# Will this change to a Trainium2 kernel pass its check?

The kernel runs 3 model parts in a row (gpt2xl, stablelm, starcoder3) on the 8 cores of one Trainium2 chip. It is written with Tile and Bass and kept as a source tree under src/, which a build step joins into one file. The check builds it, runs it in the instruction-level simulator with the race detector on, and compares the outputs with a reference. The source before the change passes.

## The change

~~~diff
--- a/src/common/norm.py
+++ b/src/common/norm.py
@@ -28,11 +28,13 @@
     s.last(m.pool, mv, m.minus_half)
     return root, mark
 def centred(m, s, line, out, src, mv, *ready):
+    if line is m.pool:
+        line.settle()
     line.wait(*ready)
     if line is m.act:
         inst = m.nc.scalar.activation(out, src, ACT.Identity, bias=mv[:, 3:4], scale=mv[:, 2:3])
     else:
-        inst = m.nc.vector.tensor_scalar(out, src, mv[:, 0:1], mv[:, 2:3], ALU.subtract, ALU.mult)
+        inst = line.e.tensor_scalar(out, src, mv[:, 0:1], mv[:, 2:3], ALU.subtract, ALU.mult)
     mark = line.tick(inst)
     s.last(line, out, src, mv)
     return mark
--- a/src/gpt2xl/front.py
+++ b/src/gpt2xl/front.py
@@ -31,7 +31,7 @@
             b = int(step[1:] or 0)
             if step[0] == "S":
                 scaled[b] = norm1.statistics(m, s, b, x[b], centred.get(b - 2))
-                if b == 5:
+                if b == 6:
                     pads.attention(m, s)
                     pads.head24(m, s)
                     pads.later(m, s)
@@ -39,7 +39,7 @@
                 g_a = g_a or consts.turned(m, s, m.stage1, m.cols1, 0, 26, m.bank[4])
                 centred[b] = norm1.centre(m, s, b, scaled[b], xhat_free.get(b - 3))
                 if b == 5:
-                    loads.out(m, s, centred[5])
+                    loads.out(m, s, centred[4], centred[5])
                     loads.mlp(m, s)
             elif step == "T6":
                 turned[b] = head24.turn(m, s, centred[b], m.xhat[0][0:96, :], m.bank[0:2], g_a)
--- a/src/gpt2xl/norm1.py
+++ b/src/gpt2xl/norm1.py
@@ -8,7 +8,8 @@
     return norm.scales(m, s, mv, c.EPS, norm.stats(m, s, x, c.CHUNKS, st, mv, (loaded, mv_free)), bias=False)[0]
 def centre(m, s, b, scaled, xhat_free):
     x, _, mv, xhat = tiles(m, b)
-    return norm.centred(m, s, m.dve, xhat, x, mv, scaled, xhat_free)
+    line = m.pool if b in (1, 3, 5) else m.dve
+    return norm.centred(m, s, line, xhat, x, mv, scaled, xhat_free)
 def columns(m, gain, bias):
     return [lambda k, r, at=at: m.cols1[0:r, at + k:at + k + 1] for at in (gain, bias)]
 def turn(m, s, b, mark, cols):
--- a/src/schedule.py
+++ b/src/schedule.py
@@ -92,6 +92,7 @@
     with section(m, "finish_b") as s:
         finish.run(m, s, (2, 3, 4, 5), m.bank[0:4], c1.CHUNKS)
     exchanges.send_y0(m, x, 1)
+def stablelm_rest(m):
     with section(m, "hidden_b") as s:
         names = ((m.w3[:, :, 0:384], "w_q"), (m.w3[:, :, 384:416], "w_k"), (m.w3[:, :, 416:448], "w_v"))
         weights(m, s, [(t, "starcoder3_" + name) for t, name in names])
@@ -117,6 +118,7 @@
             down2.short_chunks(m, s, n, m.bank[4 + 2 * n:6 + 2 * n])
     down2.scatter(m, x, 1)
 def starcoder3(m, x):
+    stablelm_rest(m)
     stablelm_down(m, x)
     with section(m, "project3") as s:
         warm.keep(m, s, m.bank[7], 8)
--- a/src/starcoder3/plan.py
+++ b/src/starcoder3/plan.py
@@ -15,14 +15,14 @@
     m.xhat3 = p("xhat3", "D", 14336, [24, 2048])
     m.y3 = p("y3", "D", 0, [24, 384])
     m.x3own = p("x3own", "D", 1024, [24, 384])
-    m.q3low = p("q3low", "H", 0, [24, 448], F32)
-    m.y3low = p("y3low", "H", 1792, [24, 384], F32)
+    m.q3low = p("q3low", "H", 3712, [24, 448], F32)
+    m.y3low = p("y3low", "H", 3712, [24, 384], F32)
     m.mixc = p("mixc", "D", 18432, [128, 24, 24])
     m.h3T = [p(f"h3T{i}", "G", 8192 + 768 * i, [128, n, 24]) for i, n in enumerate((16, 8))]
     m.q3 = p("q3", "B", 0, [24, 448], F32)
-    m.q72 = p("q72", "B", 1792, [72, 128], F32)
-    m.kn = p("kn", "B", 2304, [3, 256], F32)
-    m.vn = p("vn", "B", 3328, [3, 256], F32)
+    m.q72 = p("q72", "H", 0, [72, 128], F32)
+    m.kn = p("kn", "H", 512, [3, 256], F32)
+    m.vn = p("vn", "H", 1536, [3, 256], F32)
     m.vnb = p("vnb", "B", 4352, [3, 256])
     m.turn = [p(f"turn{i}", "B", 4864 + 512 * i, [72, 128], F32) for i in range(2)]
     m.turn += [p(f"turn{i}", "D", i * 1024, [3, 256], F32) for i in (2, 3)]
@@ -39,7 +39,7 @@
     m.pnew = p("pnew", "G", 1600, [3, 72])
     m.mixT3 = p("mixT3", "G", 1792, [128, 72])
     m.rs = p("rs", "G", 1984, [128, 72], F32)
-    m.mixall = p("mixall", "G", 2304, [128, 8, 72])
+    m.mixall = p("mixall", "H", 2560, [128, 8, 72])
     m.b3w = p("b3w", "F", 17792, [24, 448])
     m.gained3 = p("gained3", "D", 4096, [128, c.KT, 24], F32)
     m.mv3 = p("mv3", "K", 2272, [24, 4], F32)
~~~

## Review

The diff moves the pads step in src/gpt2xl/front.py from b == 5 to b == 6, adds centred[4] to loads.out, and moves odd centres to m.pool. This read asks in which order the S, C and T steps run there, and what stands before and after the pads and the loads.

~~~text
$ cat -n src/gpt2xl/front.py | sed -n '1,70p'
1	from src.common import consts, warm
2	from src.common.lines import section
3	from src.gpt2xl import config as c
4	from src.gpt2xl import head24, loads, norm1, pads, qkv, vectors
5	ORDER = ("S0 S1 C0 S2 T0 C1 S3 T1 V0 C2 S4 T2 v0 V1 C3 S5 T3 v1 V2 C4 A0 v2 T4 C5 S6 A1 T5 C6 A2 T6 "
6	         "V3 v3 L V4 v4 B0 l V5 v5 B1 B2").split()
7	def start(m):
8	    m.pid = m.nc.sync.partition_id()
9	    with section(m, "start") as s:
10	        for b in range(3):
11	            loads.x(m, s, b, by=m.act)
12	def run(m):
13	    with section(m, "front") as s:
14	        x = [None] * 3
15	        w = {"V": loads.v(m, s)}
16	        x.append(loads.x(m, s, 3))
17	        bv = vectors.of_values(m, s)
18	        x.append(loads.x(m, s, 4))
19	        w["0"] = loads.qk(m, s, 0)
20	        x.append(loads.x(m, s, 5))
21	        stage = vectors.of_heads(m, s)
22	        w["1"], w["2"] = loads.qk(m, s, 1), loads.qk(m, s, 2)
23	        w24, owned, b24 = loads.head24(m, s)
24	        x.append(owned)
25	        tables = head24.load_tables(m, s)
26	        loads.bias_out(m, s)
27	        vectors.rest(m, s)
28	        g_a = None
29	        scaled, centred, turned, xhat_free, leave, used, cols = {}, {}, {}, {}, {}, 0, None
30	        for step in ORDER:
31	            b = int(step[1:] or 0)
32	            if step[0] == "S":
33	                scaled[b] = norm1.statistics(m, s, b, x[b], centred.get(b - 2))
34	                if b == 5:
35	                    pads.attention(m, s)
36	                    pads.head24(m, s)
37	                    pads.later(m, s)
38	            elif step[0] == "C":
39	                g_a = g_a or consts.turned(m, s, m.stage1, m.cols1, 0, 26, m.bank[4])
40	                centred[b] = norm1.centre(m, s, b, scaled[b], xhat_free.get(b - 3))
41	                if b == 5:
42	                    loads.out(m, s, centred[5])
43	                    loads.mlp(m, s)
44	            elif step == "T6":
45	                turned[b] = head24.turn(m, s, centred[b], m.xhat[0][0:96, :], m.bank[0:2], g_a)
46	            elif step[0] == "T":
47	                turned[b], xhat_free[b] = norm1.turn(m, s, b, centred[b], g_a)
48	                if b == 0:
49	                    warm.keep(m, s, m.bank[7], 5)
50	            elif step[0] == "v":
51	                leave[b](bv)
52	            else:
53	                bank, used = m.bank[4 + used % 4], used + 1
54	                if step[0] == "V":
55	                    leave[b] = qkv.values(m, s, b, bank, w["V"], *turned[b])
56	                elif step == "L":
57	                    qkv24 = head24.project(m, s, bank, b24, w24, *turned[6])
58	                elif step == "l":
59	                    head24.split(m, s, bank, qkv24)
60	                else:
61	                    cols = cols or consts.turned(m, s, m.stage1b, m.cols1, 26, 3, bank, stage)
62	                    half = int(step[0] == "B")
63	                    ready = [mark for i in range(3) for mark in turned[3 * half + i]]
64	                    qkv.heads(m, s, b, half, bank, cols, w[step[1]], *ready)
65	        head24.masks(m, s, tables)
~~~

ORDER at src/gpt2xl/front.py:5-6 runs C5 before S6, so loads.out and loads.mlp (lines 41-43) now stand before the three pads functions (lines 34-37), which formerly ran at S5. This read, following the name pads there, asks on which lines the pads run, what they write, and which marks they leave.

~~~text
$ cat -n src/gpt2xl/pads.py | sed -n '1,60p'
1	from src.gpt2xl import config as c
2	def first(m):
3	    for t in (*m.wqk, m.wv, m.w24, *m.hT, m.hTown):
4	        m.nc.gpsimd.memset(t[64:128, 12, :], 0.0)
5	def attention(m, s):
6	    g = m.nc.gpsimd
7	    m.pool.settle()
8	    for t in (*m.QT, *m.KTr):
9	        m.pool.tick(g.memset(t[64:128, :, :], 0.0))
10	    m.pool.settle()
11	    for t in m.KTr:
12	        m.pool.tick(g.memset(t[64:65, :, :], 1.0))
13	    m.pool.settle()
14	    m.pool.tick(g.memset(m.V[:, :, :, 64:65], 1.0))
15	    s.last(m.pool, m.V, *m.QT, *m.KTr)
16	def head24(m, s):
17	    g = m.nc.gpsimd
18	    m.pool.settle()
19	    for t in (m.K24, m.qT24):
20	        m.pool.tick(g.memset(t[64:128], 0.0))
21	    m.pool.settle()
22	    m.pool.tick(g.memset(m.K24[64:65, :, :], 1.0))
23	    m.pool.settle()
24	    m.pool.tick(g.memset(m.V24[:, :, 64:65], 1.0))
25	    s.last(m.pool, m.K24, m.qT24, m.V24)
26	def later(m, s):
27	    m.pool.settle()
28	    for t in (m.wo, m.wup):
29	        m.pool.tick(m.nc.gpsimd.memset(t[64:128, 12, :], 0.0))
30	    s.last(m.pool, m.wo, m.wup)
31	def repeated(m, s):
32	    m.pool.settle()
33	    src = m.wup[:, :, 768:800].unsqueeze(2).to_broadcast([128, c.KT, 4, 32])
34	    m.pool.tick(m.nc.gpsimd.tensor_copy(m.wup6.rearrange("p k (g n) -> p k g n", g=4), src))
35	    s.last(m.pool, m.wup, m.wup6)
~~~

The pads run on gpsimd through m.pool with settle, tick and s.last, and src/gpt2xl/pads.py:27-30 writes rows 64:128 of chunk 12 of wo and wup after a settle, without a wait on another line's mark. This read, from the import at src/gpt2xl/front.py:2, asks what settle, tick, wait and last do in src/common/lines.py.

~~~text
$ cat -n src/common/lines.py | sed -n '1,80p'
1	from contextlib import contextmanager
2	class Line:
3	    def __init__(self, m, name, engine, step=1):
4	        self.name, self.e, self.sem, self.step = name, engine, m.tc.alloc_semaphore("line_" + name), step
5	        self.n, self.seen, self.part = 0, {}, None
6	    def tick(self, inst):
7	        inst.then_inc(self.sem, self.step)
8	        self.n += self.step
9	        return self, self.n, self.part
10	    def wait(self, *marks):
11	        for mark in marks:
12	            if mark is None or mark[2] != self.part or self.seen.get(mark[0].name, 0) >= mark[1]:
13	                continue
14	            self.seen[mark[0].name] = mark[1]
15	            self.e.wait_ge(mark[0].sem, mark[1])
16	    def mark(self):
17	        return self, self.n, self.part
18	    def settle(self):
19	        self.wait(self.mark())
20	class Section:
21	    def __init__(self, m, serial):
22	        self.m, self.ends, self.serial = m, {}, serial
23	    def last(self, line, *tensors):
24	        for t in tensors:
25	            name = t.tensor.name
26	            self.ends.setdefault(name, [self.m.arena.whole[name], {}])[1][line.name] = (line, line.n)
27	    def fill(self, done):
28	        for t, by in self.ends.values():
29	            for line, n in by.values():
30	                done.setdefault((line.sem, n), []).append(t)
31	        for line in self.m.lines:
32	            if line.n:
33	                done.setdefault((line.sem, line.n), [])
34	@contextmanager
35	def section(m, name):
36	    done, s = {}, Section(m, m.sections)
37	    m.sections += 1
38	    for line in m.lines:
39	        line.n, line.seen, line.part = 0, {}, s.serial
40	    with m.tc.tile_critical(name=name, done=done):
41	        yield s
42	        s.fill(done)
43	def make(m):
44	    nc = m.nc
45	    m.sections = 0
46	    m.pe, m.act, m.dve, m.pool, m.sp = (
47	        Line(m, n, e) for n, e in (("pe", nc.tensor), ("act", nc.scalar), ("dve", nc.vector), ("pool", nc.gpsimd), ("sp", nc.sync)))
48	    m.lines = [m.pe, m.act, m.dve, m.pool, m.sp]
~~~

src/common/lines.py:10-19 shows that a wait compares one line's count, skips marks already seen, and that settle waits for the line's own last tick. This read, from the diff's hunk in src/common/norm.py, asks which line computes the statistics and scales, and which marks guard mv and src against the centre now on m.pool.

~~~text
$ cat -n src/common/norm.py | sed -n '1,60p'
1	from concourse import mybir
2	ALU = mybir.AluOpType
3	ACT = mybir.ActivationFunctionType
4	def stats(m, s, src, chunks, st, mv, ready, again=0):
5	    nc, n = m.nc, len(chunks)
6	    m.dve.wait(*ready)
7	    for i, (a, size) in enumerate(chunks):
8	        mark = m.dve.tick(nc.vector.bn_stats(st[:, i, :], src[:, a:a + size]))
9	    return aggregate(m, s, st, mv, n, mark, again)
10	def aggregate(m, s, st, mv, n, mark, again=0):
11	    nc = m.nc
12	    m.dve.wait(mark)
13	    if again:
14	        m.dve.wait(m.dve.tick(nc.vector.tensor_copy(st[:, n:n + again, :], st[:, 0:again, :])))
15	    mark = m.dve.tick(nc.vector.bn_aggr(mv[:, 0:2], st[:, 0:n + again, :]))
16	    s.last(m.dve, st, mv)
17	    return mark
18	def scales(m, s, mv, eps, mark, bias=True):
19	    g, lo, n = m.nc.gpsimd, mv.start_partition(), mv.shape[0]
20	    m.dve.wait(mark)
21	    m.pool.wait(m.dve.tick(m.nc.vector.tensor_scalar(mv[:, 1:2], mv[:, 1:2], eps, None, ALU.add)))
22	    m.pool.settle()
23	    root = m.pool.tick(g.tensor_tensor(mv[:, 2:3], mv[:, 1:2], m.minus_half[lo:lo + n, :], ALU.pow))
24	    s.last(m.dve, mv)
25	    if bias:
26	        m.pool.wait(root)
27	        mark = m.pool.tick(g.tensor_scalar(mv[:, 3:4], mv[:, 0:1], mv[:, 2:3], -1.0, ALU.mult, ALU.mult))
28	    s.last(m.pool, mv, m.minus_half)
29	    return root, mark
30	def centred(m, s, line, out, src, mv, *ready):
31	    line.wait(*ready)
32	    if line is m.act:
33	        inst = m.nc.scalar.activation(out, src, ACT.Identity, bias=mv[:, 3:4], scale=mv[:, 2:3])
34	    else:
35	        inst = m.nc.vector.tensor_scalar(out, src, mv[:, 0:1], mv[:, 2:3], ALU.subtract, ALU.mult)
36	    mark = line.tick(inst)
37	    s.last(line, out, src, mv)
38	    return mark
~~~

The same lines.py result leaves open which tiles the centre touches. This read, from the diff's hunk in src/gpt2xl/norm1.py, asks how tiles(m, b) maps b onto mv, st and xhat buffers, and which marks turn hands back as xhat_free.

~~~text
$ cat -n src/gpt2xl/norm1.py | sed -n '1,40p'
1	from src.common import flip, norm
2	from src.gpt2xl import config as c
3	def tiles(m, b):
4	    n = c.ROWS if b == 6 else 128
5	    return m.xown if b == 6 else m.xt[b], m.st[b % 2][0:n, :, :], m.mv[b % 2][0:n, :], m.xhat[b % 3][0:n, :]
6	def statistics(m, s, b, loaded, mv_free):
7	    x, st, mv, _ = tiles(m, b)
8	    return norm.scales(m, s, mv, c.EPS, norm.stats(m, s, x, c.CHUNKS, st, mv, (loaded, mv_free)), bias=False)[0]
9	def centre(m, s, b, scaled, xhat_free):
10	    x, _, mv, xhat = tiles(m, b)
11	    return norm.centred(m, s, m.dve, xhat, x, mv, scaled, xhat_free)
12	def columns(m, gain, bias):
13	    return [lambda k, r, at=at: m.cols1[0:r, at + k:at + k + 1] for at in (gain, bias)]
14	def turn(m, s, b, mark, cols):
15	    banks = [m.bank[2 * (b % 2)], m.bank[2 * (b % 2) + 1]]
16	    tiles = [(128 * k, c.krows(k)) for k in range(c.KT)]
17	    ps = flip.transposes(m, s, m.xhat[b % 3], tiles, banks, 8, mark)
18	    gains, biases = columns(m, 0, 13)
19	    at = 128 * (b % 3)
20	    dst = lambda k: m.hT[b // 3][0:c.krows(k), k, at:at + 128]
21	    return flip.scaled(m, s, ps, dst, gains, biases, cols, first=m.act), ps[-1][1]
~~~

Norm.py:4-38, norm1.py:3-11 and front.py:33 and 40 show mv[b % 2] guarded by centred[b - 2], xhat[b % 3] by xhat_free, and the pool waiting for DVE's aggregate before the centre. Open hazards: pads against A0's writes, wo/wup loads against x, H tiles sharing bytes, and hidden_b's move. This read asks what src/schedule.py places around its two hunks.

~~~text
$ cat -n src/schedule.py | sed -n '72,150p'
72	    low, high = m.bank[0:4], m.bank[4:8]
73	    for b in range(3):
74	        block(m, x, b, (high, low)[b % 2])
75	    centred = {}
76	    def sums(s):
77	        mark = finish.run(m, s, (0, 1), low, c2.STATS, enter2.statistics(m, s))
78	        centred[0] = enter2.centre(m, s, mark)
79	    block(m, x, 3, low, sums)
80	    with section(m, "turn2") as s:
81	        enter2.turn(m, s, centred[0], m.bank[0])
82	    enter2.gather(m, x)
83	    enter3.gather_residual(m, x)
84	    exchanges.send_y0(m, x, 0)
85	    block(m, x, 4, high)
86	    exchanges.store_y0(m, 0)
87	    block(m, x, 5, low)
88	def stablelm_up(m, x):
89	    with section(m, "hidden_a") as s:
90	        for f in range(3):
91	            hidden2.run(m, s, f, m.bank[4 + 2 * (f % 2):6 + 2 * (f % 2)])
92	    with section(m, "finish_b") as s:
93	        finish.run(m, s, (2, 3, 4, 5), m.bank[0:4], c1.CHUNKS)
94	    exchanges.send_y0(m, x, 1)
95	    with section(m, "hidden_b") as s:
96	        names = ((m.w3[:, :, 0:384], "w_q"), (m.w3[:, :, 384:416], "w_k"), (m.w3[:, :, 416:448], "w_v"))
97	        weights(m, s, [(t, "starcoder3_" + name) for t, name in names])
98	        wide = lambda name: m.ins["starcoder3_" + name][None, :].partition_broadcast(24)
99	        m.stream.load(s, m.b3w, [(m.b3w[:, a:a + n], wide(name)) for a, name, n in ((0, "b_q", 384), (384, "b_k", 32), (416, "b_v", 32))])
100	        m.stream.load(s, m.bo3w, [(m.bo3w, wide("b_o"))])
101	        for f in range(3, c2.FT):
102	            hidden2.run(m, s, f, m.bank[4 + 2 * (f % 2):6 + 2 * (f % 2)])
103	        down2.pad(m, s)
104	def stablelm_down(m, x):
105	    for n in range(4):
106	        with section(m, f"down2_{n}") as s:
107	            if not n:
108	                weights(m, s, [(m.wo3, "starcoder3_w_o")])
109	            down2.chunk(m, s, n, m.bank[n])
110	        if n % 2:
111	            enter3.gather_parts(m, x, n // 2)
112	    down2.scatter(m, x, 0)
113	    with section(m, "down2_4") as s:
114	        m.act.tick(m.nc.scalar.activation(m.warm, m.minus_half, mybir.ActivationFunctionType.Exp))
115	        s.last(m.act, m.warm, m.minus_half)
116	        for n in range(2):
117	            down2.short_chunks(m, s, n, m.bank[4 + 2 * n:6 + 2 * n])
118	    down2.scatter(m, x, 1)
119	def starcoder3(m, x):
120	    stablelm_down(m, x)
121	    with section(m, "project3") as s:
122	        warm.keep(m, s, m.bank[7], 8)
123	        ready = enter3.centre(m, s, enter3.rows(m, s, m.bank[0:4]))
124	        warm.keep(m, s, m.bank[7], 6)
125	        h3 = enter3.turn(m, s, ready, m.bank[0])
126	        warm.keep(m, s, m.bank[7], 5)
127	        project3.run(m, s, h3, m.bank[1])
128	    project3.scatter(m, x)
129	    with section(m, "finish2") as s:
130	        for n in range(2):
131	            down2.finish(m, s, n, m.bank[2 + 2 * n:4 + 2 * n])
132	    down2.send(m, x)
133	    with section(m, "scores3") as s:
134	        past, new = m.bank[1:3], m.bank[3]
135	        turned = rotary3.key(m, s)
136	        views, marks = scores3.past_scores(m, s, rotary3.query(m, s, m.bank[0]), past)
137	        new_mark = scores3.new_scores(m, s, rotary3.key_columns(m, s, m.bank[4], turned), new)
138	        m.sp.wait(new_mark)
139	    exchanges.store_y0(m, 1)
140	    with section(m, "values3") as s:
141	        mark = scores3.minus_max(m, s, views, marks, new_mark, new, past, m.bank[0])
142	        marks = scores3.exponentials(m, s, views, mark, new, past)
143	        values3.run(m, s, marks, m.bank[4], m.bank[5])
144	        warm.keep(m, s, m.bank[7], 12)
145	    values3.gather(m, x)
146	    with section(m, "output3") as s:
147	        m.sp.wait(output3.run(m, s, m.bank[6]))
148	    down2.store(m)
149	    output3.send(m, x)
150	def phase(m, sems, outs, *stages):
~~~

The norm.py and norm1.py lines leave open what the moved pads and the loads touch. This grep asks where QT, KTr, wo, wup and the tiles q3low, y3low, q72, kn, vn, mixall are placed, written and read in src.

~~~text
$ grep -rnE 'm\.(QT|KTr|wo|wup|q3low|y3low|q72|kn|vn|mixall)\b' src
src/starcoder3/output.py:6:        src = m.mixall.rearrange("p c (g t x) -> p g x c t", g=2, t=3)[:, g]
src/starcoder3/output.py:8:    s.last(m.dve, m.mixall, m.mixc)
src/starcoder3/output.py:12:    gemm.summed(m, s, m.y3, low, high, m.y3low, mark, bank)
src/starcoder3/values.py:26:    x.gather(m.mixall, m.mixT3, "R p n -> S p R n")
src/starcoder3/project.py:6:    gemm.summed(m, s, m.q3, low, high, m.q3low, mark, bank)
src/starcoder3/project.py:8:    x.scatter(m.q72, m.q3[:, 0:384].rearrange("t (h e) -> t h e", h=3), "R (S t) h e -> S (R t h) e")
src/starcoder3/project.py:9:    x.scatter(m.kn, m.q3[:, 384:416], "R (S t) n -> S t (R n)")
src/starcoder3/project.py:10:    x.scatter(m.vn, m.q3[:, 416:448], "R (S t) n -> S t (R n)")
src/starcoder3/plan.py:18:    m.q3low = p("q3low", "H", 0, [24, 448], F32)
src/starcoder3/plan.py:19:    m.y3low = p("y3low", "H", 1792, [24, 384], F32)
src/starcoder3/plan.py:23:    m.q72 = p("q72", "B", 1792, [72, 128], F32)
src/starcoder3/plan.py:24:    m.kn = p("kn", "B", 2304, [3, 256], F32)
src/starcoder3/plan.py:25:    m.vn = p("vn", "B", 3328, [3, 256], F32)
src/starcoder3/plan.py:42:    m.mixall = p("mixall", "G", 2304, [128, 8, 72])
src/starcoder3/rotary.py:17:    q = turned(m, s, m.dve, halves(m.qr), halves(m.q72), 72, m.turn[0:2])
src/starcoder3/rotary.py:30:    m.pool.tick(m.nc.gpsimd.tensor_copy(m.vnb, m.vn))
src/starcoder3/rotary.py:31:    s.last(m.pool, m.vnb, m.vn)
src/starcoder3/rotary.py:32:    return turned(m, s, m.pool, halves(m.kr), halves(m.kn), 3, m.turn[2:4])
src/schedule.py:166:    phase(m, 13, [*m.p16, *m.p8, *m.recv2, m.q72, m.kn, m.vn, m.mixall, m.y1all, m.y2], starcoder3)
src/gpt2xl/project.py:27:        pairs = [(m.mixT[:, k, :], m.wo[:, k, a:a + size]) for k in range(c.KT)]
src/gpt2xl/plan.py:20:    m.QT = [p(f"QT{h}", "G", 2304 * h, [128, c.SLOTS, c.HALF]) for h in range(2)]
src/gpt2xl/plan.py:21:    m.KTr = [p(f"KTr{h}", "G", 4608 + 2304 * h, [128, c.SLOTS, c.HALF]) for h in range(2)]
src/gpt2xl/plan.py:27:    m.wo = p("wo", "A", 0, [128, c.KT, c.D])
src/gpt2xl/plan.py:28:    m.wup = p("wup", "B", 0, [128, c.KT, c.FF])
src/gpt2xl/up.py:10:        w = m.wup[:, :, 128 * f:128 * f + 128] if f < 6 else m.wup6
src/gpt2xl/pads.py:8:    for t in (*m.QT, *m.KTr):
src/gpt2xl/pads.py:11:    for t in m.KTr:
src/gpt2xl/pads.py:15:    s.last(m.pool, m.V, *m.QT, *m.KTr)
src/gpt2xl/pads.py:28:    for t in (m.wo, m.wup):
src/gpt2xl/pads.py:30:    s.last(m.pool, m.wo, m.wup)
src/gpt2xl/pads.py:33:    src = m.wup[:, :, 768:800].unsqueeze(2).to_broadcast([128, c.KT, 4, 32])
src/gpt2xl/pads.py:35:    s.last(m.pool, m.wup, m.wup6)
src/gpt2xl/scores.py:19:        inst = nc.tensor.matmul(bank.f32[:, 0:n], m.QT[half][:, slot, 128 * i:128 * i + 128], m.KTr[kh][:, slot, 0:n], start=True, stop=not last)
src/gpt2xl/scores.py:26:        s.last(m.pe, bank.f32, m.QT[half], m.KTr[kh], m.ident, m.mask_qk)
src/gpt2xl/scores.py:41:    mark = m.act.tick(nc.scalar.copy(m.QT[half][64:65, slot, :], ps))
src/gpt2xl/scores.py:44:    s.last(m.act, bank.f32, m.QT[half])
src/gpt2xl/scores.py:55:        inst = nc.tensor.matmul(bank.f32[:, lo:c.HALF], m.KTr[j // 3][:, slot, 128 * (j % 3):128 * (j % 3) + 128],
src/gpt2xl/scores.py:56:                                m.QT[half][:, slot, lo:c.HALF], start=True, stop=d < 0)
src/gpt2xl/scores.py:62:        s.last(m.pe, bank.f32, m.KTr[j // 3], m.QT[half], m.ident, m.mask_kq)
src/gpt2xl/loads.py:25:    m.stream.load(s, m.wo, tiled(m.wo, m.ins["gpt2xl_w_o"]), *after)
(42 lines in all)
~~~

The grep shows q72, kn, vn and mixall as receivers of scatter or gather (project.py:8-10, values.py:26), listed in phase 13 at src/schedule.py:166; hidden_b (lines 95-103) therefore may move across a phase boundary. This read asks what phase does with that list, and which stage closed the phase before.

~~~text
$ cat -n src/schedule.py | sed -n '150,185p'
150	def phase(m, sems, outs, *stages):
151	    with exchange.opened(m, outs, sems) as cc:
152	        x = exchange.Phase(m, cc)
153	        for stage in stages:
154	            stage(m, x)
155	        assert x.used == sems
156	def run(m):
157	    prologue(m)
158	    front.run(m)
159	    with section(m, "vectors") as s:
160	        consts.turned(m, s, m.stage1c, m.cols1, 30, 33, m.bank[6])
161	        consts.turned(m, s, m.stage2, m.cols2, 0, 80, m.bank[7])
162	    phase(m, 5, [m.mixown, m.K24, m.V24], gpt2xl_attention)
163	    phase(m, 2, m.h2T, gpt2xl_middle)
164	    gpt2xl_up(m)
165	    phase(m, 11, [*m.recv, m.h1T, m.y0odd, *m.y0all], gpt2xl_down, stablelm_up)
166	    phase(m, 13, [*m.p16, *m.p8, *m.recv2, m.q72, m.kn, m.vn, m.mixall, m.y1all, m.y2], starcoder3)
~~~

The placement lines printed give regions by letter: the hunk moves q72, kn, vn and mixall onto H and shifts q3low and y3low within it. This grep, from those plan lines, asks which tiles in src lie in region H, with which offsets and shapes.

~~~text
$ grep -rnE '"H"|H=|def (tile|place|open|close|free|p)\b|arena\.' src
src/main.py:22:    m.bank = m.arena.bank
src/starcoder3/plan.py:3:def place(m):
src/starcoder3/plan.py:4:    p = m.arena.place
src/starcoder3/plan.py:18:    m.q3low = p("q3low", "H", 0, [24, 448], F32)
src/starcoder3/plan.py:19:    m.y3low = p("y3low", "H", 1792, [24, 384], F32)
src/common/arena.py:13:    H=202_112,
src/common/arena.py:28:    def place(self, name, zone, at, shape, dtype=BF16):
src/common/lines.py:26:            self.ends.setdefault(name, [self.m.arena.whole[name], {}])[1][line.name] = (line, line.n)
src/common/tables.py:2:def place(m):
src/common/tables.py:3:    p = m.arena.place
src/common/tables.py:14:    m.stage2 = p("stage2", "H", 768, [80, 128])
src/build.py:181:    def place(name):
src/gpt2xl/config.py:11:def place(b):
src/gpt2xl/plan.py:3:def place(m):
src/gpt2xl/plan.py:4:    p = m.arena.place
src/gpt2xl/plan.py:26:    m.xres = p("xres", "H", 0, [96, c.D], F32)
src/gpt2xl/plan.py:33:    m.stage1 = p("stage1", "H", 0, [26, 128])
src/gpt2xl/plan.py:34:    m.stage1b = p("stage1b", "H", 256, [3, 128])
src/gpt2xl/plan.py:35:    m.stage1c = p("stage1c", "H", 512, [33, 128])
src/stablelm/plan.py:3:def place(m):
src/stablelm/plan.py:4:    p = m.arena.place
~~~

Phase 13 (src/schedule.py:166) opens p16, p8, recv2, y1all and y2 ahead of hidden_b, and H also holds xres and the stages. For the front, A0 now precedes the pads. This grep asks how src/gpt2xl places zones A and B, where loads wait, and which rows of QT and KTr qkv writes.

~~~text
$ grep -rnE '"[AB]", |def (out|mlp|tiled|x|heads)\b|stream\.load\(s, (m\.wo|m\.wup|m\.xt|x|t|dst)|tiled|QT, |KTr\)|\(m\.QT|\(m\.KTr|0:64, |xt\b|krows|"G", 0' src/gpt2xl
src/gpt2xl/norm1.py:5:    return m.xown if b == 6 else m.xt[b], m.st[b % 2][0:n, :, :], m.mv[b % 2][0:n, :], m.xhat[b % 3][0:n, :]
src/gpt2xl/norm1.py:16:    tiles = [(128 * k, c.krows(k)) for k in range(c.KT)]
src/gpt2xl/norm1.py:20:    dst = lambda k: m.hT[b // 3][0:c.krows(k), k, at:at + 128]
src/gpt2xl/config.py:13:def krows(k):
src/gpt2xl/norm2.py:17:    ps = flip.transposes(m, s, m.xhat2, [(128 * k, c.krows(k)) for k in range(c.KT)], banks, 9, *ready)
src/gpt2xl/norm2.py:19:    flip.scaled(m, s, ps, lambda k: m.h2own[0:c.krows(k), :, k, :], gains, biases, pad)
src/gpt2xl/project.py:15:    last = banks[1].bf16[0:64, 4 * n:5 * n]
src/gpt2xl/project.py:20:    b = flip.copied(m, s, m.act, m.mixT[0:64, 12, :], last, mark, banks[1])
src/gpt2xl/head24.py:12:    ps = flip.transposes(m, s, xhat, [(128 * k, c.krows(k)) for k in range(c.KT)], banks, 8, mark)
src/gpt2xl/head24.py:13:    return flip.scaled(m, s, ps, lambda k: m.hTown[0:c.krows(k), k, :], gains, biases, cols, first=m.act)
src/gpt2xl/head24.py:23:    ps = bank.bf16[0:64, 0:192]
src/gpt2xl/head24.py:30:    flip.copied(m, s, m.act, m.qT24[0:64, :], ps[:, 0:96], mark, bank)
src/gpt2xl/head24.py:32:    x.gather(m.K24[0:64, :, :], m.kT24, "R p t -> S p R t")
src/gpt2xl/head24.py:39:    marks = [m.stream.load(s, dst, [(dst, t[0:768][None, :].partition_broadcast(96))]) for dst, t in zip(m.tables, (keys, queries))]
src/gpt2xl/plan.py:11:    m.xt = [p(f"xt{b}", "A", 3200 * b, [128, c.D]) for b in range(c.BLOCKS)]
src/gpt2xl/plan.py:27:    m.wo = p("wo", "A", 0, [128, c.KT, c.D])
src/gpt2xl/plan.py:28:    m.wup = p("wup", "B", 0, [128, c.KT, c.FF])
src/gpt2xl/plan.py:29:    m.wdn = p("wdn", "B", 20800, [128, 6, c.D])
src/gpt2xl/plan.py:30:    m.wdn6 = p("wdn6", "B", 40000, [128, 400])
src/gpt2xl/vectors.py:15:    return m.stream.load(s, t, [(t[0:1, :], q(0, 128)), (t[1:2, :], k(0, 128)), (t[2:3, 0:64], q(128, 64)), (t[2:3, 64:128], k(128, 64))])
src/gpt2xl/vectors.py:27:        m.stream.load(s, dst, [(dst, i["starcoder3_" + name][0:1, :].to_broadcast([72, 64]))])
src/gpt2xl/pads.py:8:    for t in (*m.QT, *m.KTr):
src/gpt2xl/pads.py:15:    s.last(m.pool, m.V, *m.QT, *m.KTr)
src/gpt2xl/scores.py:41:    mark = m.act.tick(nc.scalar.copy(m.QT[half][64:65, slot, :], ps))
src/gpt2xl/loads.py:2:from src.common.stream import tiled
src/gpt2xl/loads.py:4:def x(m, s, b, by=None):
src/gpt2xl/loads.py:5:    return m.stream.load(s, m.xt[b], [(m.xt[b], m.ins["gpt2xl_x"][128 * b:128 * b + 128, :])], by=by)
src/gpt2xl/loads.py:10:        todo += tiled(dst[:, :, at:at + n], m.ins["gpt2xl_" + name][:, cols])
src/gpt2xl/loads.py:11:    return m.stream.load(s, dst, todo)
src/gpt2xl/loads.py:24:def out(m, s, *after):
src/gpt2xl/loads.py:25:    m.stream.load(s, m.wo, tiled(m.wo, m.ins["gpt2xl_w_o"]), *after)
src/gpt2xl/loads.py:26:def mlp(m, s):
src/gpt2xl/loads.py:27:    m.stream.load(s, m.wup, tiled(m.wup, m.ins["gpt2xl_w_up"]))
src/gpt2xl/loads.py:29:    m.stream.load(s, m.wdn, tiled(m.wdn, w[0:768, :]))
src/gpt2xl/qkv.py:5:def heads(m, s, i, half, bank, cols, *ready):
src/gpt2xl/qkv.py:7:    (low, l), (high, h) = (((m.QT, 0), (m.QT, 1)), ((m.KTr, 0), (m.KTr, 1)), ((m.QT, 2), (m.KTr, 2)))[i]
src/gpt2xl/qkv.py:15:    a = m.act.tick(nc.scalar.activation(low[half][0:64, l, :], ps[0:64, :], ACT.Identity, bias=col[0:64, :]))
src/gpt2xl/qkv.py:17:    d = m.dve.tick(nc.vector.tensor_scalar(high[half][0:64, h, :], ps[64:128, :], col[64:128, :], None, ALU.add))
~~~

The same lines leave open whether the tiles that phase 13 opens share bytes with what hidden_b (src/schedule.py:95-103) reads and writes. This read, from the stablelm plan file that the placement grep listed, asks where recv2 and the tiles of hidden2 and down2 lie.

~~~text
$ cat -n src/stablelm/plan.py | sed -n '1,60p'
1	from src.common.arena import F32
2	from src.stablelm import config as c
3	def place(m):
4	    p = m.arena.place
5	    m.wg = p("wg", "C", 0, [128, c.KT, 640])
6	    m.wu = p("wu", "C", 20480, [128, c.KT, 640])
7	    m.wgu = p("wgu", "C", 40960, [128, c.KT, 128])
8	    m.wd2 = p("wd2", "A", 0, [128, c.FT, c.D])
9	    m.xhatl = p("xhatl", "F", 2048, [96, c.D])
10	    m.h1own = [p(f"h1own{j}", "G", 13952 + 512 * j, [128, c.KT, 16]) for j in range(2)]
11	    m.h1T = p("h1T", "B", 0, [128, 16, 256])
12	    m.gained = p("gained", "F", 0, [128, 2, 256], F32)
13	    m.part2 = [p(f"part2{n}", "B", 8448 + 2048 * n, [128, 1024]) for n in range(2)] + [p("part22", "B", 12544, [128, c.D])]
14	    m.hid2 = [p(f"hid2{i}", "G", 1920 * i, [128, n, c.T]) for i, n in enumerate((5, 1))]
15	    m.silu = [p(f"silu{i}", "G", 2304 + 768 * i, [128, c.T], F32) for i in range(2)]
16	    m.recv2 = [p(f"recv2{j}", "F", 9600 + 4096 * j, [128, c.D]) for j in range(2)]
17	    m.y1 = p("y1own", "G", 4096, [96, c.D])
18	    m.st2 = p("st2", "K", 1824, [96, 5, 6], F32)
19	    m.mv2 = p("mv2", "K", 2272, [96, 4], F32)
~~~

xt ends before wo's chunk 12 in zone A, and qkv.py:15-17 writes rows 0:64, so the pads stay disjoint. hid2 and silu lie in G, h1T in B, recv2 in F. Following the plan hunk, this read asks where p16, p8, y1all, y2, w3, b3w and bo3w lie, and whether hidden_b's tiles meet any opened one.

~~~text
$ cat -n src/starcoder3/plan.py | sed -n '1,62p'
1	from src.common.arena import F32
2	from src.starcoder3 import config as c
3	def place(m):
4	    p = m.arena.place
5	    m.KT3 = p("KT3", "A", 24576, [128, c.PAIRS, c.NJ, 128])
6	    m.Kn = p("Kn", "E", 0, [128, c.PAIRS, c.NJ, 128])
7	    m.V3 = p("V3", "E", 0, [128, c.PAIRS, c.NJ, 128])
8	    m.y0odd = p("y0odd", "B", 16896, [64, 1600])
9	    m.w3 = p("w3", "B", 20800, [128, c.KT, 448])
10	    m.wo3 = p("wo3", "C", 0, [128, c.KT, 384])
11	    m.p16 = [p(f"p16{n}", "D", 2048 * n, [128, 1024]) for n in range(2)]
12	    m.p8 = [p(f"p8{n}", "D", 4096 + 2048 * n, [64, 1024]) for n in range(2)]
13	    m.y2 = p("y2", "E", 0, [24, 8, 384])
14	    m.x3 = p("x3", "D", 8192, [24, c.D])
15	    m.xhat3 = p("xhat3", "D", 14336, [24, 2048])
16	    m.y3 = p("y3", "D", 0, [24, 384])
17	    m.x3own = p("x3own", "D", 1024, [24, 384])
18	    m.q3low = p("q3low", "H", 0, [24, 448], F32)
19	    m.y3low = p("y3low", "H", 1792, [24, 384], F32)
20	    m.mixc = p("mixc", "D", 18432, [128, 24, 24])
21	    m.h3T = [p(f"h3T{i}", "G", 8192 + 768 * i, [128, n, 24]) for i, n in enumerate((16, 8))]
22	    m.q3 = p("q3", "B", 0, [24, 448], F32)
23	    m.q72 = p("q72", "B", 1792, [72, 128], F32)
24	    m.kn = p("kn", "B", 2304, [3, 256], F32)
25	    m.vn = p("vn", "B", 3328, [3, 256], F32)
26	    m.vnb = p("vnb", "B", 4352, [3, 256])
27	    m.turn = [p(f"turn{i}", "B", 4864 + 512 * i, [72, 128], F32) for i in range(2)]
28	    m.turn += [p(f"turn{i}", "D", i * 1024, [3, 256], F32) for i in (2, 3)]
29	    m.qr = p("qr", "B", 5888, [72, 128])
30	    m.kr = p("kr", "B", 6144, [3, 256])
31	    m.qT3 = p("qT3", "B", 6656, [128, 72])
32	    m.kT3 = p("kT3", "B", 6816, [128, 2, 3])
33	    m.mx3 = [p(f"mx3{i}", "B", 6848 + 160 * i, [128, 72]) for i in range(3)]
34	    m.snb = p("snb", "B", 7328, [3, 72])
35	    m.diag = p("diag", "B", 7488, [72, 72])
36	    m.neg72 = p("neg72", "B", 7648, [72, 1], F32)
37	    m.bo3w = p("bo3w", "B", 7680, [24, 384])
38	    m.P3 = p("P3", "G", 0, [128, c.NJ, c.NS])
39	    m.pnew = p("pnew", "G", 1600, [3, 72])
40	    m.mixT3 = p("mixT3", "G", 1792, [128, 72])
41	    m.rs = p("rs", "G", 1984, [128, 72], F32)
42	    m.mixall = p("mixall", "G", 2304, [128, 8, 72])
43	    m.b3w = p("b3w", "F", 17792, [24, 448])
44	    m.gained3 = p("gained3", "D", 4096, [128, c.KT, 24], F32)
45	    m.mv3 = p("mv3", "K", 2272, [24, 4], F32)
46	    m.cosb = p("cosb", "K", 3040, [72, 64])
47	    m.sinb = p("sinb", "K", 3168, [72, 64])
48	    m.ss = p("ss", "K", 3296, [72, 2, 64], F32)
49	    m.st3 = p("st3", "K", 1952, [24, 6, 6], F32)
50	    m.pick8 = p("pick8", "K", 3808, [64, 24])
51	    m.mask3 = p("mask3", "K", 3872, [3, 2, 3, 12])
~~~

These lines put p16 at D 0 and 2048, p8 at D 4096 and 6144, y2 at E 0, w3 at B 20800, bo3w at B 7680 and b3w at F 17792; y1all is not shown. Recv2 ends at 9600 + 4096 + 4096 = 17792, where b3w begins, taking D = 2048 and two bytes per value from likely BF16 tiles. Question: does the check pass with the unshown placements?

## Verdict

1. Odd centres move to m.pool. norm.py:20-23 makes the pool wait for DVE after the aggregate, and settle orders the root before the centre. mv reuse waits for centred[b - 2] (front.py:33); xhat reuse waits for xhat_free (front.py:40). PE receives the pool's mark in T.
2. loads.out overwrites xt in zone A. centred[5] formerly covered the DVE readers; centred[4] now covers DVE's S5 and C4, centred[5] the pool's centres.
3. The pads now follow A0, C5 and the loads. qkv.py:15-17 writes rows 0:64, pads.py:8-12 rows 64:128. Chunk 12 of wo lies beyond xt, and S6 makes the pool wait for DVE work after C4. The loads likely write rows 0:64 of chunk 12; tiled was not read.
4. hidden_b now runs after phase 13 opens its receivers. At the old places mixall (G 2304) met silu0 (G 2304), and q72, kn and vn met h1T (B 0). The new H ranges are q72 0-512, kn 512-1536, vn 1536-2560, mixall 2560-3712, then q3low and y3low from 3712. Those two share bytes, but serve project3 and output3, separate sections.
5. The largest risk is an opened tile under hidden_b. p16, p8, recv2 and y2 show no overlap with the hidden_b tiles whose places were read; y1all, exchange.opened and down2.pad stay open, likely harmless.

Forecast: passes.

## The check

~~~text
tile_stack_gpt2xl_stablelm_starcoder3.py: 44 modules, 1667 lines
Relative error of output 0 in the simulator: 3.959e-03
Relative error of output 1 in the simulator: 5.572e-03
Relative error of output 2 in the simulator: 6.181e-03
1 passed
~~~

## What the pass rests on

The check passed, which settles the result but not the reason, and it did not show y1all's placement. Centred[4] in loads.out guards xt[4] against the load of wo. This read, from the import in src/gpt2xl/loads.py:2, asks which engine the load waits on, and whether it waits for anything else that covers C4.

~~~text
$ cat -n src/common/stream.py | sed -n '1,60p'
1	from src.common.lines import Line
2	RING = 8
3	class Stream:
4	    def __init__(self, m):
5	        self.m, self.n = m, 0
6	        self.slots = [Line(m, f"load{i}", None, step=16) for i in range(RING)]
7	        m.lines += self.slots
8	    def load(self, s, dst, parts, *after, reads=(), by=None):
9	        slot, line = self.slots[self.n % RING], by or self.m.sp
10	        self.n += 1
11	        if slot.n:
12	            line.wait(slot.mark())
13	        line.wait(*after)
14	        for to, src in parts:
15	            mark = slot.tick(line.e.dma_start(to, src))
16	        s.last(slot, dst, *reads)
17	        return mark
18	def tiled(dst, src):
19	    n, rest = divmod(src.shape[0], 128)
20	    parts = [(dst[:, 0:n, :], src[0:n * 128, :].rearrange("(k p) n -> p k n", p=128))]
21	    return parts + ([(dst[0:rest, n, :], src[n * 128:, :])] if rest else [])
~~~

The same check result leaves open what else stands on the pool between C4 and C5. This grep, from the line names in src/common/lines.py:46-48, asks where gpt2xl and its stages tick or wait on m.pool, so that a path from C4 to centred[5] would be seen.

~~~text
$ grep -rnE 'm\.pool\.|m\.pool\b|nc\.gpsimd' src/gpt2xl
src/gpt2xl/norm1.py:11:    line = m.pool if b in (1, 3, 5) else m.dve
src/gpt2xl/norm2.py:13:    m.pool.wait(mark)
src/gpt2xl/norm2.py:14:    pad = m.pool.tick(m.nc.gpsimd.memset(m.h2own[64:128, :, 12, :], 0.0))
src/gpt2xl/norm2.py:15:    s.last(m.pool, m.h2own)
src/gpt2xl/norm2.py:21:    m.pool.settle()
src/gpt2xl/norm2.py:22:    mark = m.pool.tick(m.nc.gpsimd.tensor_tensor(m.xres, m.xres, m.rowd, ALU.add))
src/gpt2xl/norm2.py:23:    s.last(m.pool, m.xres, m.rowd)
src/gpt2xl/project.py:6:    m.pool.settle()
src/gpt2xl/project.py:7:    m.pool.tick(m.nc.gpsimd.tensor_tensor(m.xres, m.xown, m.rowb, ALU.add))
src/gpt2xl/project.py:8:    s.last(m.pool, m.xres, m.xown, m.rowb)
src/gpt2xl/project.py:11:    pad = m.pool.tick(nc.gpsimd.memset(m.mixT[64:128, 12, :], 0.0))
src/gpt2xl/project.py:12:    s.last(m.pool, m.mixT)
src/gpt2xl/head24.py:44:    g = m.nc.gpsimd
src/gpt2xl/head24.py:45:    m.pool.wait(*ready)
src/gpt2xl/head24.py:47:        m.pool.settle()
src/gpt2xl/head24.py:48:        m.pool.tick(g.tensor_tensor(m.bounds[2 + i], m.bounds[0], m.bounds[1], op))
src/gpt2xl/head24.py:49:        m.pool.settle()
src/gpt2xl/head24.py:50:        m.pool.tick(g.tensor_scalar(m.masks24[i], m.tables[i], m.bounds[2 + i], NEVER, beyond, ALU.mult))
src/gpt2xl/head24.py:51:    s.last(m.pool, *m.bounds, *m.tables, *m.masks24)
src/gpt2xl/pads.py:4:        m.nc.gpsimd.memset(t[64:128, 12, :], 0.0)
src/gpt2xl/pads.py:6:    g = m.nc.gpsimd
src/gpt2xl/pads.py:7:    m.pool.settle()
src/gpt2xl/pads.py:9:        m.pool.tick(g.memset(t[64:128, :, :], 0.0))
src/gpt2xl/pads.py:10:    m.pool.settle()
src/gpt2xl/pads.py:12:        m.pool.tick(g.memset(t[64:65, :, :], 1.0))
src/gpt2xl/pads.py:13:    m.pool.settle()
src/gpt2xl/pads.py:14:    m.pool.tick(g.memset(m.V[:, :, :, 64:65], 1.0))
src/gpt2xl/pads.py:15:    s.last(m.pool, m.V, *m.QT, *m.KTr)
src/gpt2xl/pads.py:17:    g = m.nc.gpsimd
src/gpt2xl/pads.py:18:    m.pool.settle()
src/gpt2xl/pads.py:20:        m.pool.tick(g.memset(t[64:128], 0.0))
src/gpt2xl/pads.py:21:    m.pool.settle()
src/gpt2xl/pads.py:22:    m.pool.tick(g.memset(m.K24[64:65, :, :], 1.0))
src/gpt2xl/pads.py:23:    m.pool.settle()
src/gpt2xl/pads.py:24:    m.pool.tick(g.memset(m.V24[:, :, 64:65], 1.0))
src/gpt2xl/pads.py:25:    s.last(m.pool, m.K24, m.qT24, m.V24)
src/gpt2xl/pads.py:27:    m.pool.settle()
src/gpt2xl/pads.py:29:        m.pool.tick(m.nc.gpsimd.memset(t[64:128, 12, :], 0.0))
src/gpt2xl/pads.py:30:    s.last(m.pool, m.wo, m.wup)
src/gpt2xl/pads.py:32:    m.pool.settle()
(42 lines in all)
~~~

The same check result leaves open what A0 does between C4 and C5 in ORDER. This read, from the grep lines of src/gpt2xl/qkv.py, asks on which engines heads and values run and whether either makes the pool or PE wait for DVE work after C4.

~~~text
$ cat -n src/gpt2xl/qkv.py | sed -n '1,50p'
1	from concourse import mybir
2	from src.gpt2xl import config as c
3	ACT = mybir.ActivationFunctionType
4	ALU = mybir.AluOpType
5	def heads(m, s, i, half, bank, cols, *ready):
6	    nc = m.nc
7	    (low, l), (high, h) = (((m.QT, 0), (m.QT, 1)), ((m.KTr, 0), (m.KTr, 1)), ((m.QT, 2), (m.KTr, 2)))[i]
8	    ps = bank.f32[:, 0:c.HALF]
9	    m.pe.wait(*ready, *bank.freed)
10	    for k in range(c.KT):
11	        inst = nc.tensor.matmul(ps, m.wqk[i][:, k, :], m.hT[half][:, k, :], start=k == 0, stop=k == c.KT - 1)
12	    mark = m.pe.tick(inst)
13	    col = m.cols1[:, 26 + i:27 + i]
14	    m.act.wait(mark, cols)
15	    a = m.act.tick(nc.scalar.activation(low[half][0:64, l, :], ps[0:64, :], ACT.Identity, bias=col[0:64, :]))
16	    m.dve.wait(mark, cols)
17	    d = m.dve.tick(nc.vector.tensor_scalar(high[half][0:64, h, :], ps[64:128, :], col[64:128, :], None, ALU.add))
18	    bank.freed = (a, d)
19	    s.last(m.pe, m.wqk[i], bank.f32, m.hT[half])
20	    s.last(m.act, bank.f32, m.cols1, low[half])
21	    s.last(m.dve, bank.f32, m.cols1, high[half])
22	def values(m, s, b, bank, *ready):
23	    nc = m.nc
24	    ps = bank.f32[:, 0:192]
25	    m.pe.wait(*ready, *bank.freed)
26	    for k in range(c.KT):
27	        inst = nc.tensor.matmul(ps, m.hT[b // 3][:, k, 128 * (b % 3):128 * (b % 3) + 128], m.wv[:, k, :], start=k == 0, stop=k == c.KT - 1)
28	    mark = m.pe.tick(inst)
29	    s.last(m.pe, m.hT[b // 3], m.wv, bank.f32)
30	    def leave(bv):
31	        heads = lambda t: t.rearrange("p (s e) -> p s e", s=c.SLOTS)
32	        m.dve.wait(mark, bv)
33	        bank.freed = (m.dve.tick(nc.vector.tensor_tensor(m.V[:, b, :, 0:64], heads(ps), heads(m.bv), ALU.add)),)
34	        s.last(m.dve, bank.f32, m.V, m.bv)
35	    return leave
~~~

The load waits on sp for its slot's earlier use and for the marks in after (stream.py:9-13); the qkv.py lines show no pool wait, and the grep's 40 of 42 lines show no pool work tying C4 to C5. Question: does the check report xt[4] and wo once sp no longer waits for C4?

Centred[4] makes sp wait for DVE's C4 before it starts the load of wo, whose chunks at A 0 cover xt[4] at A 12800. C5 runs on the pool and waits for the root of S5, which the pool computes after DVE work issued before C4, and for PE's turn of block 2; neither covers C4. Without centred[4] the load is left with its slot's mark and that of C5, so the DMA writes bytes of xt[4] that C4 reads, with no semaphore between them. The race detector should name a RaceCondition.

~~~diff
--- a/src/gpt2xl/front.py
+++ b/src/gpt2xl/front.py
@@ -39,7 +39,7 @@
                 g_a = g_a or consts.turned(m, s, m.stage1, m.cols1, 0, 26, m.bank[4])
                 centred[b] = norm1.centre(m, s, b, scaled[b], xhat_free.get(b - 3))
                 if b == 5:
-                    loads.out(m, s, centred[4], centred[5])
+                    loads.out(m, s, centred[5])
                     loads.mlp(m, s)
             elif step == "T6":
                 turned[b] = head24.turn(m, s, centred[b], m.xhat[0][0:96, :], m.bank[0:2], g_a)
~~~

A data race: the simulator should stop with a RaceCondition between the DMA write of wo, likely chunks 4 or 0 to 11 as one transfer, and DVE's read of xt4 in the centre of block 4.

~~~text
tile_stack_gpt2xl_stablelm_starcoder3.py: 44 modules, 1667 lines
E   concourse.bass_interp.WorkerRaceCondition: Worker process crashed during simulation: 1 (exit code 1), 2 (exit code 1), 3 (exit code 1), 4 (exit code 1), 5 (exit code 1), 6 (exit code 1), 7 (exit code 1), 8 (exit code 1)
E   Worker 1 raised bass_rust.RaceCondition: Single-core race (core 0)
E   WRITE(timed_kernel/wo_154) without proper synchronization with prior op READ(timed_kernel/xt4_124) which is DVE instruction #68, but this WRITE is only synchronized with DVE instructions through #61. The current op is SDMA packets on HWDGE queue of SP (qSPDynamicHW) engines 0,1,2,3,4,5,6,7,8,9,10,11,12,13,14,15 (#53 on engine 0).
E   Prior Instruction I-643 : DVE TensorScalarPtr out=[dt.bfloat16@timed_kernel/centred1_127_set:[[1600, 128], [1, 1600]]] in=[dt.bfloat16@timed_kernel/xt4_124_set:[[1600, 128], [1, 1600]], dt.float32@timed_kernel/mv0_165_set:[[4, 128], [1, 1]], dt.float32@timed_kernel/mv0_165_set+2:[[4, 128], [1, 1]]] op0=AluOpType.subtract reverse0=False op1=AluOpType.mult reverse1=False apply_transpose=False is_tensor_scalar_addr=False is_scalar_tensor_tensor=False is_tensor_tensor_scan=False negate_second_output=False  update:S[line_dve]++1 layer=timed_kernel
E   Current Instruction I-703 :  SP DMACopy wait:S[line_pool]>=9 out=[dt.bfloat16@timed_kernel/wo_154_set:[[20800, 128], [1600, 12], [1, 1600]]] in=[dt.bfloat16@gpt2xl_w_o_set:[[1600, 128], [204800, 12], [1, 1600]]] queue=qSPDynamicHW mode=Copy oob_is_err=True cce_op=AluOpType.bypass single_packet=False ant_dge_precooked=True  update:S[line_load0]+=16 layer=timed_kernel
E   Prior READ AP: PhysicalAccessPattern(ap=[[1600, 128], [1, 1600]], offset=0, dtype=dt.bfloat16, dynamic_ap_info=None, memref='timed_kernel/xt4_124', memsetref='timed_kernel/xt4_124_set', shape_register=None, bass_ap=None)
E   Current WRITE AP: PhysicalAccessPattern(ap=[[20800, 128], [1600, 12], [1, 1600]], offset=0, dtype=dt.bfloat16, dynamic_ap_info=None, memref='timed_kernel/wo_154', memsetref='timed_kernel/wo_154_set', shape_register=None, bass_ap=None)
E   Shadow view of prior READ:106
E   Shadow view of current WRITE:641
E   Prior Instruction Traceback:
E     File "test_sim_stack_gpt2xl_stablelm_starcoder3.py", line 1161, in test_tile_stack_gpt2xl_stablelm_starcoder3
E       _rtest()
E     File "test_sim_stack_gpt2xl_stablelm_starcoder3.py", line 867, in test_tile_stack_gpt2xl_stablelm_starcoder3
E       _ret = tile_stack_gpt2xl_stablelm_starcoder3_kernel(tc, ins, outs)
E     File "src/main.py:30, in tile_stack_gpt2xl_stablelm_starcoder3_kernel
E       schedule__run(m)
E     File "src/schedule.py:160, in schedule__run
E       gpt2xl_front__run(m)
E     File "src/gpt2xl/front.py:40, in gpt2xl_front__run
E       centred[b] = gpt2xl_norm1__centre(m, s, b, scaled[b], xhat_free.get(b - 3))
E     File "src/gpt2xl/norm1.py:12, in gpt2xl_norm1__centre
E       return common_norm__centred(m, s, line, xhat, x, mv, scaled, xhat_free)
E     File "src/common/norm.py:37, in common_norm__centred
E       inst = line.e.tensor_scalar(out, src, mv[:, 0:1], mv[:, 2:3], common_norm__ALU.subtract, common_norm__ALU.mult)
E   Current Instruction Traceback:
E     File "test_sim_stack_gpt2xl_stablelm_starcoder3.py", line 1161, in test_tile_stack_gpt2xl_stablelm_starcoder3
E       _rtest()
E     File "test_sim_stack_gpt2xl_stablelm_starcoder3.py", line 867, in test_tile_stack_gpt2xl_stablelm_starcoder3
E       _ret = tile_stack_gpt2xl_stablelm_starcoder3_kernel(tc, ins, outs)
E     File "src/main.py:30, in tile_stack_gpt2xl_stablelm_starcoder3_kernel
E       schedule__run(m)
E     File "src/schedule.py:160, in schedule__run
E       gpt2xl_front__run(m)
E     File "src/gpt2xl/front.py:42, in gpt2xl_front__run
E       gpt2xl_loads__out(m, s, centred[5])
E     File "src/gpt2xl/loads.py:25, in gpt2xl_loads__out
E       m.stream.load(s, m.wo, common_stream__tiled(m.wo, m.ins["gpt2xl_w_o"]), *after)
E     File "src/common/stream.py:15, in load
E       mark = slot.tick(line.e.dma_start(to, src))
E   caused by RuntimeError: in instruction I-703: OpDebugInfo(OpDebugInfoData { op_name: None, tensorizer_id: None, filename: Some("tile_stack_gpt2xl_stablelm_starcoder3.py"), lineno: Some(104), bass_funcname: Some("common_stream__Stream.load"), kernel_name: Some("test_tile_stack_gpt2xl_stablelm_starcoder3:timed_kernel"), 
E   (The other workers' errors are in this exception's `raised`, and on stderr.)
1 failed
~~~

## Why

In src/gpt2xl/front.py, C4 reads xt4 on DVE while C5 now runs on the pool, and wo overlaps xt4 in zone A. The changed call of loads.out gives SP both centred[4] and centred[5], one mark from DVE and one from the pool. With both, the check passed; with centred[4] removed, it ended in a RaceCondition: the write of wo waited on line_pool >= 9 and was synchronized with DVE through #61, while the read of xt4 was #68. The runs do not isolate the moved pads, the new H placements or hidden_b's move into the last phase.

In these runs the load of wo held where its waited marks covered C4 on the line that read xt4, and raced where they did not.

Read before the verdict: src/gpt2xl/front.py:1-70, src/gpt2xl/pads.py:1-60, src/common/lines.py:1-80, src/common/norm.py:1-60, src/gpt2xl/norm1.py:1-40, src/schedule.py:72-150, src/schedule.py:150-185, src/stablelm/plan.py:1-60, src/starcoder3/plan.py:1-62.
